# Will this change to a Trainium2 kernel pass its check?

The kernel runs 3 model parts in a row (aimv2, helium, llama1b) on the 8 cores of one Trainium2 chip. It is written with Tile and Bass and kept as a source tree under src/, which a build step joins into one file. The check builds it, runs it in the instruction-level simulator with the race detector on, and compares the outputs with a reference. The source before the change passes.

## The change

~~~diff
--- a/src/aimv2/front.py
+++ b/src/aimv2/front.py
@@ -1,13 +1,13 @@
 from src.aimv2 import attend, norm, qkv
 from src.common import pe
 def run(nc, A, L, W, R):
-    norm.gains(nc, A, L, W)
-    pe.warm(nc, A, L, 9)
+    pe.warm(nc, A, L, 13)
     factors = [norm.factor(nc, A, L, W, i) for i in range(4)]
     turned, hT = {}, {}
     def turn(i):
         turned[i] = norm.turn(nc, A, L, W, R, i, norm.rows(nc, A, L, i, factors[i]))
     turn(0)
+    norm.gains(nc, A, L, W)
     pe.warm(nc, A, L, 2)
     turn(1)
     hT[0] = norm.gain(nc, A, L, R, 0, turned[0])
--- a/src/aimv2/loads.py
+++ b/src/aimv2/loads.py
@@ -7,7 +7,7 @@
     x, ident = ins["aimv2_x"], slice(0, 128)
     W.load("consts", table[:, ident], part=A["consts"][:, ident], key="ident", queue=nc.scalar)
     for i in range(4):
-        W.load("a_x", x[config.rows_of(i):config.rows_of(i) + 128, :], part=A["a_x"][:, i, :], key=("a_x", i))
+        W.load("a_x", x[config.rows_of(i):config.rows_of(i) + 128, :], part=A["a_x"][:, i, :], key=("a_x", i), queue=nc.scalar if i % 2 else None)
     for c, g in enumerate(("aimv2_g_a", "aimv2_g_m")):
         W.load("a_g2", ins[g][:].rearrange("(p k) -> p k", k=8), part=A["a_g2"][:, c, :], key=("a_g2", c), queue=nc.scalar)
     for name in ("k", "q", "v"):
--- a/src/aimv2/mlp.py
+++ b/src/aimv2/mlp.py
@@ -22,11 +22,11 @@
         L.dve.last(A[f"a_hid{c}"], A[f"a_sil{c}"])
         L.act.last(A[f"a_sil{c}"])
         L.pe.last(A[f"a_hmT{c}"])
-def down(nc, A, L, R, name):
+def down(nc, A, L, R, name, banks):
     c, first, count = config.PARTS[name]
     w = config.PIECES[c][1]
     n = 64 // w
-    for j in range(count // n):
+    for j in banks:
         bank = R.take(nc.tensor)
         for i in range(n):
             last = pe.group(nc, A.f32(bank)[:, i * 8 * w:(i + 1) * 8 * w],
@@ -34,5 +34,5 @@
         at = L.pe.up(last)
         out = A[f"a_yp{name}"][:, :, j * n:(j + 1) * n, :].rearrange("p s c t -> p c s t")
         evac.leave(nc, A, L, R, "dve" if j % 2 else "act", bank, at, out, A.f32(bank).rearrange("p (c s t) -> p c s t", c=n, s=8))
-    L.ends(A, act=f"a_yp{name}", dve=f"a_yp{name}")
+        L.ends(A, **{"dve" if j % 2 else "act": f"a_yp{name}"})
 
--- a/src/aimv2/norm.py
+++ b/src/aimv2/norm.py
@@ -4,7 +4,7 @@
 ALU = mybir.AluOpType
 def gains(nc, A, L, W):
     W.hold(nc.vector, ("a_g2", 0), ("a_g2", 1))
-    L.dve.up(nc.vector.tensor_copy(out=A["a_g"][:, :, :], in_=A["a_g2"][:, :, :]))
+    L.dve.hold(nc.vector, L.dve.up(nc.vector.tensor_copy(out=A["a_g"][:, :, :], in_=A["a_g2"][:, :, :])))
     L.dve.last(A["a_g2"])
 def factor(nc, A, L, W, i):
     ss = A["a_ss"][:, i:i + 1]
--- a/src/aimv2/stages.py
+++ b/src/aimv2/stages.py
@@ -41,14 +41,13 @@
         L.ends(A, pe="a_wo a_mixS a_sq ones consts", act="a_xrT a_x1 a_sq a_rs eps", dve="a_xrT a_x1 a_xg a_g a_rs")
     for c in range(3):
         K.X.move(K.A[f"a_hmT{c}"][:, :, :, :], K.A[f"a_hm{c}"][:, :, :], repeat="R p k t -> S p R k t")
-    K.resume("last", h_loads.raw("v"), h_loads.output(0, 1, 2))
     with K.section("helium_fold_q") as (nc, A, L, W, R):
         fold.gains(nc, A, L, W)
         fold.chunks(nc, A, L, W, "q", range(6))
         L.ends(A, dve="h_g2 h_g")
         angles.turn(nc, A, L, R)
         pe.warm(nc, A, L, 20)
-def up(K, c, folds):
+def up(K, c, folds, *more):
     with K.section(f"aimv2_up{c}") as (nc, A, L, W, R):
         if c == 2:
             nc.scalar.preload_act_table_set("silu_and_others")
@@ -56,18 +55,23 @@
             hidden.up(nc, A, L, R, c, m)
             for name, ks in folds[m]:
                 fold.chunks(nc, A, L, W, name, ks)
+            if m == 0 and more:
+                L.pe.hold(nc.sync, 1)
+                for load in more:
+                    load(nc, A, W, K.ins)
         if c:
             nc.scalar.preload_act_table_set(norms.TABLES)
         L.ends(A, pe="a_wg a_wu")
-def down(K, name, folds=()):
+def down(K, name, banks=(0, 1), folds=()):
     c, _, count = config.PARTS[name]
     with K.section(f"aimv2_down{name}") as (nc, A, L, W, R):
-        hidden.down(nc, A, L, R, name)
+        hidden.down(nc, A, L, R, name, banks)
         for what, ks in folds:
             fold.chunks(nc, A, L, W, what, ks)
         L.ends(A, pe=f"a_wd a_hid{c}")
-    K.X.move(K.A[f"a_rp{name}"][:, :, :, :], K.A[f"a_yp{name}"][:, :, :, :].rearrange("p s k t -> p (s k t)"), "parts",
-             rearrange="R p (S k t) -> S p R k t", sizes=dict(R=8, S=8, k=count, t=config.PIECES[c][1]))
+    if banks[-1] == 1:
+        K.X.move(K.A[f"a_rp{name}"][:, :, :, :], K.A[f"a_yp{name}"][:, :, :, :].rearrange("p s k t -> p (s k t)"), "parts",
+                 rearrange="R p (S k t) -> S p R k t", sizes=dict(R=8, S=8, k=count, t=config.PIECES[c][1]))
 def close(K, c):
     names = [name for name, (piece, _, _) in config.PARTS.items() if piece == c]
     with K.section(f"aimv2_close{c}") as (nc, A, L, W, R):
--- a/src/common/norms.py
+++ b/src/common/norms.py
@@ -4,14 +4,14 @@
 TABLES = "natural_log_exp_and_others"
 EPS = {1e-5: 0, 1e-6: 1}
 def constants(nc, A, L):
+    L.dve.hold(nc.tensor, L.dve.up(nc.vector.memset(A["zeros"][:, :], 0.0)))
+    L.dve.last(A["zeros"])
     for value, c in EPS.items():
         L.pool.up(nc.gpsimd.memset(A["eps"][:, c:c + 1], value))
     L.pool.up(nc.gpsimd.memset(A["ones"][:, :], 1.0))
-    L.pool.up(nc.gpsimd.memset(A["zeros"][:, :], 0.0))
     L.pool.up(nc.gpsimd.memset(A["row1"][:, :], 1.0))
-    L.pool.last(A["eps"], A["ones"], A["zeros"], A["row1"])
+    L.pool.last(A["eps"], A["ones"], A["row1"])
     L.pool.hold(nc.scalar, L.pool.n)
-    L.pool.hold(nc.tensor, L.pool.n)
 def root(nc, A, L, sums, out, n, eps):
     rows = sums.shape[0]
     a = L.act.up(nc.scalar.activation(out=out, in_=sums, func=ACT.Ln, scale=1.0 / n, bias=A["eps"][0:rows, EPS[eps]:EPS[eps] + 1]))
--- a/src/helium/qkv.py
+++ b/src/helium/qkv.py
@@ -10,27 +10,26 @@
         out = A.f32(bank)[:, c * w:(c + 1) * w].rearrange("p (i r t) -> p r i t", r=8, t=16)
         last = pe.group(nc, out, ((A[name][:, k, at:at + 128], y[:, :, k, :].rearrange("p r (i t) -> p r i t", t=16)) for k in range(8)))
     return bank, L.pe.up(last)
-def first(nc, A, L, R, part):
-    cs = rope.tables(nc, A, L, R, part, rope.factors(nc, A, L, R, part))
+def factors(nc, A, L, R, part):
+    rope.tables(nc, A, L, R, part, rope.factors(nc, A, L, R, part))
+    L.ends(A, dve=f"h_csT h_csr{part} h_rs{part}")
+def keys(nc, A, L, R, part):
     bank, n = product(nc, A, L, R, part, 0)
-    L.dve.hold(nc.vector, cs)
-    d = rope.products(nc, A, L, part, bank, n, 0, 2)
+    rope.products(nc, A, L, part, bank, n, 0, 2)
     R.free(bank, L.dve)
-    L.ends(A, pe="h_fq h_fk", dve=f"h_csT h_csr{part}")
-    return d
-def second(nc, A, L, R, part, d=0):
+    L.ends(A, pe=f"a_yT{part} h_fq h_fk", dve=f"h_csr{part} h_qc{part}")
+def values(nc, A, L, R, part):
     w = 128 * (1 + part)
     bank, n = product(nc, A, L, R, part, 2)
-    rope.sums(nc, A, L, R, part, 0, 2, d)
-    L.dve.hold(nc.vector, d)
-    d = rope.products(nc, A, L, part, bank, n, 2, 3)
-    v = A[f"h_vb{part}"][:, :]
-    n = L.dve.up(nc.vector.tensor_tensor(out=v, in0=A.f32(bank)[:, w:2 * w], in1=A[f"h_rs{part}"][:, :], op=ALU.mult))
+    rope.products(nc, A, L, part, bank, n, 2, 3)
+    L.dve.up(nc.vector.tensor_tensor(out=A[f"h_vb{part}"][:, :], in0=A.f32(bank)[:, w:2 * w], in1=A[f"h_rs{part}"][:, :], op=ALU.mult))
     R.free(bank, L.dve)
-    rope.sums(nc, A, L, R, part, 2, 3, d)
-    L.dve.hold(nc.tensor, n)
+    L.ends(A, pe=f"a_yT{part} h_fq h_fv", dve=f"h_rs{part} h_csr{part} h_qc{part} h_vb{part}")
+def sums(nc, A, L, R, part):
+    v = A[f"h_vb{part}"]
+    for a, b in ((0, 2), (2, 3)):
+        rope.sums(nc, A, L, R, part, a, b, 0)
     evac.turned(nc, A, L, R, "act", [v[:, i * 128:(i + 1) * 128] for i in range(1 + part)], consts.get(A, "ident"),
                 128, 128, A["h_v"][:, part:2 * part + 1, :], "p (i e) -> p i e", e=128)
-    L.ends(A, pe=f"a_yT{part} h_fq h_fv h_qc{part} h_vb{part} consts", act="h_qr h_v",
-           dve=f"h_rs{part} h_csr{part} h_qc{part} h_vb{part}")
+    L.ends(A, pe=f"h_qc{part} h_vb{part} consts", act="h_qr h_v")
 
--- a/src/helium/stages.py
+++ b/src/helium/stages.py
@@ -6,16 +6,18 @@
     with K.section("helium_scout") as (nc, A, L, W, R):
         scouting.run(nc, A, L, R)
     K.X.move(K.A["h_scoutA"][:, :, :, :], K.A["h_scout"][:, :, :], repeat="R p h t -> S p R h t")
-def project(K, p):
-    with K.section(f"helium_qkv{p}") as (nc, A, L, W, R):
-        qkv.second(nc, A, L, R, p, qkv.first(nc, A, L, R, p))
-def project_first(K):
-    with K.section("helium_kq1") as (nc, A, L, W, R):
-        qkv.first(nc, A, L, R, 1)
-        L.ends(A, pe="a_yT1", dve="h_rs1 h_qc1")
-def project_second(K):
-    with K.section("helium_qv1") as (nc, A, L, W, R):
-        qkv.second(nc, A, L, R, 1)
+def factors(K, p):
+    with K.section(f"helium_factors{p}") as (nc, A, L, W, R):
+        qkv.factors(nc, A, L, R, p)
+def keys(K, p):
+    with K.section(f"helium_keys{p}") as (nc, A, L, W, R):
+        qkv.keys(nc, A, L, R, p)
+def values(K, p):
+    with K.section(f"helium_values{p}") as (nc, A, L, W, R):
+        qkv.values(nc, A, L, R, p)
+def sums(K, p):
+    with K.section(f"helium_sums{p}") as (nc, A, L, W, R):
+        qkv.sums(nc, A, L, R, p)
 def touch(K):
     with K.section("helium_touch") as (nc, A, L, W, R):
         scouting.touch(nc, A, L)
--- a/src/llama1b/project.py
+++ b/src/llama1b/project.py
@@ -13,16 +13,18 @@
     L.dve.up(nc.vector.tensor_reduce(out=A["l_s16"][:, :], in_=A["l_sq"][:, :, :].rearrange("p j b -> p b j"), axis=X, op=ALU.add))
     L.ends(A, act="h_x3A l_sq", dve="h_x3A l_h l_g l_sq l_s16")
 def run(nc, A, L, R):
-    other = R.take(nc.tensor)
+    bank, other = R.keep(R.take(nc.tensor)), R.take(nc.tensor)
+    def product(name, first, width):
+        return pe.group(nc, A.f32(bank)[0:16, first:first + width], ((A["l_h"][:, j, :], A[name][:, j, :]) for j in range(16)))
+    product("l_wk", 256, 64)
+    product("l_wv", 320, 64)
     ss = A.f32(other)[0:16, 0:1]
     n = L.pe.up(nc.tensor.matmul(ss, A["l_s16"][:, :], A["l_ones"][:, :], start=True, stop=True))
+    L.pe.up(product("l_wq", 0, 256))
     L.pe.hold(nc.scalar, n)
-    n = norms.root(nc, A, L, ss, A["l_rs"][:, :], 2048, config.EPS)
+    norms.root(nc, A, L, ss, A["l_rs"][:, :], 2048, config.EPS)
     R.free(other, L.act)
-    bank = R.take(nc.tensor)
-    for name, cols in (("l_wk", slice(256, 320)), ("l_wv", slice(320, 384)), ("l_wq", slice(0, 256))):
-        last = pe.group(nc, A.f32(bank)[0:16, cols], ((A["l_h"][:, j, :], A[name][:, j, :]) for j in range(16)))
-    q = L.pe.up(last)
+    L.pe.last(A.banks[bank])
     L.ends(A, pe="l_h l_wq l_wk l_wv l_s16 l_ones", act="l_rs eps")
-    return bank, q, n
+    return bank
 
--- a/src/llama1b/rope.py
+++ b/src/llama1b/rope.py
@@ -2,9 +2,7 @@
 from src.common import consts, evac
 from src.llama1b import config
 ALU = mybir.AluOpType
-def turn(nc, A, L, R, bank, q, rs):
-    L.pe.hold(nc.vector, q)
-    L.act.hold(nc.vector, rs)
+def turn(nc, A, L, R, bank):
     psum, a, b = A.f32(bank)[0:16, :], A["l_a"], A["l_b"]
     x = psum[:, 0:320].rearrange("p (h c e) -> p h c e", h=5, c=2)
     def table(name, c):
--- a/src/llama1b/stages.py
+++ b/src/llama1b/stages.py
@@ -22,7 +22,10 @@
         L.dve.hold(nc.gpsimd, 1)
 def project(K):
     with K.section("llama1b_project") as (nc, A, L, W, R):
-        rope.turn(nc, A, L, R, *projections.run(nc, A, L, R))
+        K.held = projections.run(nc, A, L, R)
+def turn(K):
+    with K.section("llama1b_rope") as (nc, A, L, W, R):
+        rope.turn(nc, A, L, R, K.held)
 def place(K):
     with K.section("llama1b_place") as (nc, A, L, W, R):
         rope.place(nc, A, L, R)
--- a/src/schedule.py
+++ b/src/schedule.py
@@ -13,66 +13,76 @@
     with K.exchanges():
         aimv2.attention(K)
         aimv2.output(K)
-        aimv2.up(K, 0, ((("q", (6,)),), (("q", (7,)),), (("k", (0, 1)),)))
-        aimv2.down(K, "0", (("k", (2, 3)),))
+        aimv2.up(K, 0, ((("q", (6,)),), (("q", (7,)),), (("k", (0, 1)),)), h_loads.raw("v"), h_loads.output(0, 1, 2))
+        aimv2.down(K, "0", folds=(("k", (2, 3)),))
         K.resume("parts", h_loads.output(3), l_loads.weights("k", "v"))
         aimv2.up(K, 1, ((("k", (4, 5, 6)),), (("k", (7,)), ("v", (0, 1))), (("v", (2, 3, 4)),)))
         aimv2.close(K, 0)
-        aimv2.down(K, "10")
+        aimv2.down(K, "10", (0,))
         aimv2.factor(K, 0)
-        aimv2.down(K, "11", (("v", (5, 6, 7)),))
+        aimv2.down(K, "10", (1,))
+        aimv2.down(K, "11", folds=(("v", (5, 6, 7)),))
         helium.touch(K)
         K.resume("parts", l_loads.weights("q"))
         aimv2.up(K, 2, ((), (), ()))
         helium.scout(K)
         aimv2.close(K, 1)
-        aimv2.down(K, "2")
+        aimv2.down(K, "2", (0,))
         aimv2.factor(K, 1)
+        aimv2.down(K, "2", (1,))
         llama.tables(K)
         helium.residual(K, (0,))
         helium.answer(K)
         K.resume("last", l_loads.cache("K"), l_loads.cache("V"), l_loads.output)
-        helium.project(K, 0)
+        helium.factors(K, 0)
+        helium.keys(K, 0)
+        helium.values(K, 0)
+        helium.factors(K, 1)
+        helium.sums(K, 0)
+        helium.keys(K, 1)
         helium.scores(K, 0)
+        helium.values(K, 1)
+        llama.gain(K)
+        llama.project(K)
         helium.divide(K, 0)
         helium.turn_weights(K, 0)
         helium.mix(K, 0)
-        helium.project_first(K)
-        llama.gain(K)
+        llama.turn(K)
+        llama.pairs(K, "K", (0,))
+        llama.keys(K, range(0, 4))
+        helium.sums(K, 1)
+        aimv2.close(K, 2)
+        llama.place(K)
+        llama.pairs(K, "K", (1,))
+        llama.keys(K, range(4, 8))
+        llama.scores(K)
+        helium.scores(K, 1)
         helium.send(K, 0)
-        llama.project(K)
-        helium.project_second(K)
-        llama.pairs(K, "K")
-        llama.keys(K, range(0, 8))
-        llama.place(K)
-        llama.scores(K)
-        for i in (1, 2):
-            helium.scores(K, i)
+        llama.exponents(K)
         helium.divide(K, 1)
+        helium.scores(K, 2)
+        llama.divide(K)
         helium.turn_weights(K, 1)
-        llama.exponents(K)
-        helium.divide(K, 2)
-        llama.pairs(K, "V", (0,))
-        llama.divide(K)
+        llama.turn_weights(K)
         helium.mix(K, 1)
         helium.send(K, 1)
+        for c in (0, 1):
+            llama.pairs(K, "V", (c,))
+        helium.divide(K, 2)
+        llama.mix(K)
         helium.turn_weights(K, 2)
-        llama.turn_weights(K)
-        llama.pairs(K, "V", (1,))
         helium.mix(K, 2)
         helium.send(K, 2)
-        llama.mix(K)
-        aimv2.close(K, 2)
+        llama.output(K)
         helium.residual(K, (1, 2))
-        llama.output(K)
         helium.output(K, 0)
+        store_block(K, outs, 0, 2)
         aimv2.rows(K)
         for c in range(3):
             aimv2.result(K, c)
         for i in range(4):
             rows = slice(i * 128, (i + 1) * 128)
             store(K, outs[0][rows, :], K.A["a_y0A"][:, i, :])
-        store_block(K, outs, 0, 2)
         helium.output(K, 1)
         helium.output(K, 2)
         store_block(K, outs, 1)
~~~

## Review

The change moves norm.gains in src/aimv2/front.py behind turn(0) and adds a vector hold inside it, in the norm.py hunk. This read starts from that hunk: which engine reads a_g, which waits does norm.gain take, and which counts do factor, rows and turn return?

~~~text
$ cat -n src/aimv2/norm.py | sed -n '1,60p'
1	from concourse import mybir
2	from src.aimv2 import config
3	from src.common import consts, norms, pe
4	ALU = mybir.AluOpType
5	def gains(nc, A, L, W):
6	    W.hold(nc.vector, ("a_g2", 0), ("a_g2", 1))
7	    L.dve.up(nc.vector.tensor_copy(out=A["a_g"][:, :, :], in_=A["a_g2"][:, :, :]))
8	    L.dve.last(A["a_g2"])
9	def factor(nc, A, L, W, i):
10	    ss = A["a_ss"][:, i:i + 1]
11	    W.hold(nc.scalar, ("a_x", i))
12	    L.act.hold(nc.scalar, norms.square_sum(nc, L, A["a_x"][:, i, :], A["a_junk"][:, :], ss))
13	    return norms.root(nc, A, L, ss, A["a_ss"][:, 4 + i:5 + i], 1024, config.EPS)
14	def rows(nc, A, L, i, at):
15	    L.act.hold(nc.vector, at)
16	    return norms.scale_rows(nc, L, A["a_hs"][:, i, :], A["a_x"][:, i, :], A["a_ss"][:, 4 + i:5 + i])
17	def turn(nc, A, L, W, R, i, at):
18	    W.hold(nc.tensor, "ident")
19	    L.dve.hold(nc.tensor, at)
20	    banks = []
21	    for g in range(2):
22	        bank = R.take(nc.tensor)
23	        last = pe.turn(nc, [A.f32(bank)[:, k * 128:(k + 1) * 128] for k in range(4)],
24	                       [A["a_hs"][:, i, 4 * g + k::8] for k in range(4)], consts.get(A, "ident"))
25	        banks.append((bank, L.pe.up(last)))
26	    return banks
27	def gain(nc, A, L, R, i, banks):
28	    for g, (bank, at) in enumerate(banks):
29	        L.pe.hold(nc.vector, at)
30	        ks = slice(4 * g, 4 * g + 4)
31	        n = L.dve.up(nc.vector.tensor_tensor(out=A["a_hT"][:, ks, i * 128:(i + 1) * 128],
32	                                             in0=A.f32(bank).rearrange("p (k t) -> p k t", k=4),
33	                                             in1=A["a_g"][:, 0, ks].unsqueeze(2).to_broadcast((128, 4, 128)), op=ALU.mult))
34	        R.free(bank, L.dve)
35	    return n
~~~

norm.py showed that a_g is written on nc.vector at line 7 and read on nc.vector at line 33, while factor waits per key ("a_x", i) on nc.scalar at line 11. The loads hunk moves odd a_x loads to another queue. Where are the classes and methods behind W, L, hold, last, ends, take, keep and resume defined?

~~~text
$ grep -rnE '^\s*(class |def (load|hold|last|ends|up|take|free|keep|resume|section|exchanges|move|warm|group|store\w*)\b)' src
src/aimv2/stages.py:51:def up(K, c, folds):
src/aimv2/mlp.py:6:def up(nc, A, L, R, c, m):
src/schedule.py:82:def store(K, out, src):
src/schedule.py:85:def store_block(K, outs, i, parts=1):
src/common/kit.py:4:class Kit:
src/common/kit.py:14:    def exchanges(self):
src/common/kit.py:18:    def warm(self, count):
src/common/kit.py:21:    def resume(self, group, *loads):
src/common/kit.py:29:    def section(self, name):
src/common/arena.py:9:class Arena:
src/common/stream.py:1:class Stream:
src/common/stream.py:8:    def load(self, name, src, part=None, key=None, queue=None):
src/common/stream.py:22:    def hold(self, engine, *keys):
src/common/lanes.py:2:class Lane:
src/common/lanes.py:5:    def up(self, ins, by=1):
src/common/lanes.py:9:    def hold(self, engine, n):
src/common/lanes.py:13:    def last(self, *tensors):
src/common/lanes.py:15:class Lanes:
src/common/lanes.py:22:    def ends(self, A, **names):
src/common/lanes.py:27:    def section(self, name):
src/common/ring.py:1:class Ring:
src/common/ring.py:6:    def take(self, engine):
src/common/ring.py:15:    def keep(self, bank):
src/common/ring.py:18:    def free(self, bank, lane):
src/common/exchange.py:10:class Exchange:
src/common/exchange.py:17:    def move(self, out, src, group="last", **pattern):
src/common/pe.py:2:def group(nc, out, pairs):
src/common/pe.py:11:def warm(nc, A, L, count):
src/build.py:43:class Module:
src/build.py:158:def load(name):
src/llama1b/loads.py:6:    def load(nc, A, W, ins):
src/llama1b/loads.py:13:    def load(nc, A, W, ins):
src/helium/loads.py:6:    def load(nc, A, W, ins):
src/helium/loads.py:17:    def load(nc, A, W, ins):
~~~

The definitions lie in src/common: stream.py, lanes.py, ring.py, kit.py, exchange.py, arena.py and pe.py. What do the lines of lanes.py that name sem, wait, self., ends, del, yield or last hold?

~~~text
$ grep -rnE 'sem|wait|self\.|ends|del |yield|last' src/common/lanes.py
4:        self.home, self.sem, self.n, self.seen = home, home.tc.alloc_semaphore(name), 0, {}
6:        ins.then_inc(self.sem, by)
7:        self.n += by
8:        return self.n
10:        if n > self.seen.get(engine.engine, 0):
11:            engine.wait_ge(self.sem, n)
12:            self.seen[engine.engine] = n
13:    def last(self, *tensors):
14:        self.home.done.setdefault((self.sem, self.n), []).extend(t[:] for t in tensors)
17:        self.tc, self.done = tc, None
18:        self.pe, self.act, self.dve, self.pool = (Lane(self, n) for n in ("pe", "act", "dve", "pool"))
19:        self.loads = [Lane(self, f"load{i}") for i in range(loads)]
21:        return (nc.vector, self.dve) if on == "dve" else (nc.scalar, self.act)
22:    def ends(self, A, **names):
25:                getattr(self, lane).last(*(A[name] for name in text.split()))
28:        lanes = [self.pe, self.act, self.dve, self.pool, *self.loads]
31:        self.done = {}
32:        with self.tc.tile_critical(name=name, done=self.done):
33:            yield
36:                    self.done.setdefault((lane.sem, lane.n), [])
37:        self.done = None
~~~

The definitions list placed load and hold in src/common/stream.py lines 8 and 22. The loads hunk gives two a_x loads nc.scalar as queue and up gets loads in mid-section. Which semaphore does each load raise, and how does hold count it?

~~~text
$ cat -n src/common/stream.py | sed -n '1,50p'
1	class Stream:
2	    def __init__(self, nc, A, lanes):
3	        self.nc, self.A, self.lanes = nc, A, lanes
4	        self.at, self.ticket, self.past, self.sent, self.depth = 0, {}, set(), [], len(lanes.loads)
5	    def open(self):
6	        self.past |= set(self.ticket)
7	        self.ticket, self.sent = {}, []
8	    def load(self, name, src, part=None, key=None, queue=None):
9	        engine = queue or self.nc.sync
10	        lane = self.lanes.loads[self.at % len(self.lanes.loads)]
11	        self.at += 1
12	        if lane.n:
13	            lane.hold(engine, lane.n)
14	        if len(self.sent) >= self.depth:
15	            before, n = self.sent[-self.depth]
16	            before.hold(engine, n)
17	        dst = self.A[name][:] if part is None else part
18	        lane.up(engine.dma_start(out=dst, in_=src), 16)
19	        self.sent.append((lane, lane.n))
20	        self.ticket[key or name] = (lane, lane.n)
21	        lane.last(self.A[name])
22	    def hold(self, engine, *keys):
23	        for key in keys:
24	            assert key in self.ticket or key in self.past, key
25	            if key in self.ticket:
26	                lane, n = self.ticket[key]
27	                lane.hold(engine, n)
~~~

The definitions list placed resume and section in src/common/kit.py lines 21 and 29. The stages hunk replaces K.resume by loads called inside up after L.pe.hold(nc.sync, 1). What does resume wait for before it issues loads, and what does section do at its ends?

~~~text
$ cat -n src/common/kit.py | sed -n '1,60p'
1	from contextlib import contextmanager
2	from concourse.mybir import EngineType as E
3	from src.common import arena, consts, exchange, lanes, pe, ring, stream
4	class Kit:
5	    def __init__(self, tc, ins, tables, received):
6	        self.tc, self.nc, self.ins, self.received = tc, tc.nc, ins, received
7	        self.A = arena.Arena(self.nc)
8	        self.A.plan(*tables)
9	        self.table = self.nc.inline_tensor(consts.table(), "consts")
10	        self.L = lanes.Lanes(tc, 12)
11	        self.W, self.R = stream.Stream(self.nc, self.A, self.L), ring.Ring(self.A, range(7))
12	        self.X, self.pid, self.held = None, None, None
13	    @contextmanager
14	    def exchanges(self):
15	        ordered = {E.PE, E.DVE, E.Pool, E.SP}
16	        with self.tc.manual_schedule(engines=ordered), exchange.opened(self.tc, [self.A[n][:] for n in self.received], 28) as self.X:
17	            yield
18	    def warm(self, count):
19	        with self.section("warm") as (nc, A, L, W, R):
20	            pe.warm(nc, A, L, count)
21	    def resume(self, group, *loads):
22	        self.X.settle(group)
23	        with self.section("resume") as (nc, A, L, W, R):
24	            L.pool.hold(nc.sync, L.pool.up(nc.gpsimd.memset(A["tick"][:, :], 0.0)))
25	            L.pool.last(A["tick"])
26	            for load in loads:
27	                load(nc, A, W, self.ins)
28	    @contextmanager
29	    def section(self, name):
30	        with self.L.section(name):
31	            self.W.open()
32	            self.R.open()
33	            self.A.ready.clear()
34	            yield self.nc, self.A, self.L, self.W, self.R
~~~

stream.py: each load takes the next of twelve lanes, so queue alone differs and keys carry their own lane and count; kit.py: resume settles an exchange and holds a pool memset first. From the norms.py and project.py hunks: who reads ones, row1 and zeros without the lost pool hold, and who sets or reads K.held and kept banks?

~~~text
$ grep -rnE 'constants\(|"ones"|"row1"|"zeros"|\.held|keep|banks\b|front\.run|kept|"tick"' src
src/aimv2/stages.py:14:        norms.constants(nc, A, L)
src/aimv2/stages.py:15:        cache.constants(nc, A, L)
src/aimv2/stages.py:25:        front.run(nc, A, L, W, R)
src/aimv2/norm.py:20:    banks = []
src/aimv2/norm.py:25:        banks.append((bank, L.pe.up(last)))
src/aimv2/norm.py:26:    return banks
src/aimv2/norm.py:27:def gain(nc, A, L, R, i, banks):
src/aimv2/norm.py:28:    for g, (bank, at) in enumerate(banks):
src/aimv2/output.py:33:    c = L.pe.up(pe.group(nc, s, ((A["ones"][:, :], sq[:, k, :]) for k in range(8))))
src/aimv2/mlp.py:8:    banks = []
src/aimv2/mlp.py:12:        banks.append((bank, L.pe.up(pe.group(nc, out, ((A[name][:, k, at:at + w], hT[:, :, k, :]) for k in range(8))))))
src/aimv2/mlp.py:14:    L.pe.hold(nc.scalar, banks[0][1])
src/aimv2/mlp.py:15:    s = L.act.up(nc.scalar.activation(out=sil, in_=A.f32(banks[0][0])[0:w, 0:n], func=ACT.Silu))
src/aimv2/mlp.py:16:    R.free(banks[0][0], L.act)
src/aimv2/mlp.py:17:    L.pe.hold(nc.vector, banks[1][1])
src/aimv2/mlp.py:19:    L.dve.up(nc.vector.tensor_tensor(out=A[f"a_hid{c}"][0:w, m, :], in0=sil, in1=A.f32(banks[1][0])[0:w, 0:n], op=ALU.mult))
src/aimv2/mlp.py:20:    R.free(banks[1][0], L.dve)
src/aimv2/close.py:28:    L.pe.hold(nc.scalar, L.pe.up(pe.group(nc, s, ((A["ones"][:, 0:1], sq[:, k, :]) for k in range(8)))))
src/aimv2/front.py:14:    first = qkv.banks(nc, R)
src/aimv2/front.py:23:    second = qkv.banks(nc, R)
src/aimv2/attend.py:12:    L.dve.last(A.banks[bank])
src/aimv2/qkv.py:4:def banks(nc, R):
src/common/kit.py:12:        self.X, self.pid, self.held = None, None, None
src/common/kit.py:24:            L.pool.hold(nc.sync, L.pool.up(nc.gpsimd.memset(A["tick"][:, :], 0.0)))
src/common/kit.py:25:            L.pool.last(A["tick"])
src/common/arena.py:12:        self.banks = [nc.alloc_psum_tensor(f"bank{i}", (128, 512), F32) for i in range(8)]
src/common/arena.py:33:        return self.banks[b][:, :]
src/common/arena.py:35:        return self.banks[b][:, :].bitcast(BF)
src/common/consts.py:12:TENSORS = [("consts", (128, TOTAL), BF), ("pick", (128, PICK), BF), ("ones", (128, 128), BF), ("zeros", (128, 128), BF),
src/common/consts.py:13:           ("row1", (1, 128), F32), ("eps", (128, 2), F32), ("tick", (1, 1), F32)]
src/common/ring.py:2:    def __init__(self, A, banks):
src/common/ring.py:3:        self.A, self.banks, self.at, self.credit, self.kept = A, banks, 0, {}, set()
src/common/ring.py:7:        while self.banks[self.at % len(self.banks)] in self.kept:
src/common/ring.py:9:        bank = self.banks[self.at % len(self.banks)]
src/common/ring.py:15:    def keep(self, bank):
src/common/ring.py:16:        self.kept.add(bank)
src/common/ring.py:19:        self.kept.discard(bank)
src/common/ring.py:21:        lane.last(self.A.banks[bank])
src/common/pe.py:12:    zeros = A["zeros"]
src/common/pe.py:17:    L.pe.last(zeros, A.banks[SPARE])
(70 lines in all)
~~~

The grep showed norms.constants called at src/aimv2/stages.py line 14, front.run at line 25, and ring.py skipping kept banks at line 7; its output stopped before helium and llama1b, so K.held stays unshown there. Which sections hold constants, warm, loads and front.run, and what surrounds the removed resume?

~~~text
$ cat -n src/aimv2/stages.py | sed -n '1,60p'
1	from src.aimv2 import close as closing
2	from src.aimv2 import config, front, loads
3	from src.aimv2 import mlp as hidden
4	from src.aimv2 import output as projection
5	from src.common import norms, pe
6	from src.helium import angles, fold
7	from src.helium import loads as h_loads
8	from src.llama1b import cache
9	from src.llama1b import loads as l_loads
10	def attention(K):
11	    with K.section("aimv2_attention") as (nc, A, L, W, R):
12	        nc.scalar.preload_act_table_set(norms.TABLES)
13	        loads.first(nc, A, W, K.ins, K.table)
14	        norms.constants(nc, A, L)
15	        cache.constants(nc, A, L)
16	        loads.output(nc, A, W, K.ins, 0)
17	        K.pid = nc.sync.partition_id()
18	        loads.second(nc, A, W, K.ins, K.pid)
19	        loads.output(nc, A, W, K.ins, 1)
20	        loads.third(nc, A, W, K.ins, K.table)
21	        h_loads.small(nc, A, W, K.ins)
22	        l_loads.small(nc, A, W, K.ins)
23	        loads.choice(nc, A, W, K.table, K.pid)
24	        h_loads.raw("q", (0,))(nc, A, W, K.ins)
25	        front.run(nc, A, L, W, R)
26	    K.X.move(K.A["a_mixS"][:, :, :], K.A["a_mixT"][:, :], "mix", rearrange="R e (S t) -> S e R t", sizes=dict(R=8, S=8, t=64))
27	def output(K):
28	    K.resume("mix", h_loads.raw("q", (1,)), h_loads.raw("k"), loads.fourth)
29	    with K.section("helium_twice") as (nc, A, L, W, R):
30	        angles.twice(nc, A, L, W)
31	    K.warm(12)
32	    with K.section("aimv2_output") as (nc, A, L, W, R):
33	        n = projection.residual(nc, A, L, W, R)
34	        for g in range(2):
35	            s = projection.project(nc, A, L, R, g, n)
36	        pe.warm(nc, A, L, 2)
37	        n = projection.factor(nc, A, L, R, A["a_sq"], A["a_rs"][:, :], s, 1024, config.EPS)
38	        for c in range(3):
39	            projection.spread(nc, A, L, c, n)
40	        nc.scalar.preload_act_table_set("silu_and_others")
41	        L.ends(A, pe="a_wo a_mixS a_sq ones consts", act="a_xrT a_x1 a_sq a_rs eps", dve="a_xrT a_x1 a_xg a_g a_rs")
42	    for c in range(3):
43	        K.X.move(K.A[f"a_hmT{c}"][:, :, :, :], K.A[f"a_hm{c}"][:, :, :], repeat="R p k t -> S p R k t")
44	    K.resume("last", h_loads.raw("v"), h_loads.output(0, 1, 2))
45	    with K.section("helium_fold_q") as (nc, A, L, W, R):
46	        fold.gains(nc, A, L, W)
47	        fold.chunks(nc, A, L, W, "q", range(6))
48	        L.ends(A, dve="h_g2 h_g")
49	        angles.turn(nc, A, L, R)
50	        pe.warm(nc, A, L, 20)
51	def up(K, c, folds):
52	    with K.section(f"aimv2_up{c}") as (nc, A, L, W, R):
53	        if c == 2:
54	            nc.scalar.preload_act_table_set("silu_and_others")
55	        for m in range(3):
56	            hidden.up(nc, A, L, R, c, m)
57	            for name, ks in folds[m]:
58	                fold.chunks(nc, A, L, W, name, ks)
59	        if c:
60	            nc.scalar.preload_act_table_set(norms.TABLES)
~~~

stages.py: loads.first, constants and front.run share section aimv2_attention, lines 11-25; the earlier aimv2 lines name ones only at output.py 33 and close.py 28, in other sections. Following front.run: does any norm.gain precede the moved norm.gains?

~~~text
$ cat -n src/aimv2/front.py | sed -n '1,50p'
1	from src.aimv2 import attend, norm, qkv
2	from src.common import pe
3	def run(nc, A, L, W, R):
4	    norm.gains(nc, A, L, W)
5	    pe.warm(nc, A, L, 9)
6	    factors = [norm.factor(nc, A, L, W, i) for i in range(4)]
7	    turned, hT = {}, {}
8	    def turn(i):
9	        turned[i] = norm.turn(nc, A, L, W, R, i, norm.rows(nc, A, L, i, factors[i]))
10	    turn(0)
11	    pe.warm(nc, A, L, 2)
12	    turn(1)
13	    hT[0] = norm.gain(nc, A, L, R, 0, turned[0])
14	    first = qkv.banks(nc, R)
15	    qkv.block(nc, A, L, W, first, 0, "kqv", hT[0])
16	    turn(2)
17	    hT[1] = norm.gain(nc, A, L, R, 1, turned[1])
18	    at = qkv.block(nc, A, L, W, first, 1, "kqv", hT[1])
19	    for name in "kqv":
20	        qkv.leave(nc, A, L, R, first, 0, name, "act", at)
21	    turn(3)
22	    hT[2] = norm.gain(nc, A, L, R, 2, turned[2])
23	    second = qkv.banks(nc, R)
24	    qkv.block(nc, A, L, W, second, 2, "kqv", hT[2])
25	    hT[3] = norm.gain(nc, A, L, R, 3, turned[3])
26	    at = qkv.block(nc, A, L, W, second, 3, "kq", hT[3])
27	    qkv.leave(nc, A, L, R, second, 1, "k", "dve", at)
28	    qkv.leave(nc, A, L, R, second, 1, "q", "act", at)
29	    s = {i: attend.scores(nc, A, L, R, i) for i in (0, 1)}
30	    e = {i: attend.exponents(nc, A, L, R, i, *s[i]) for i in (0, 1)}
31	    at = qkv.block(nc, A, L, W, second, 3, "v", 0)
32	    qkv.leave(nc, A, L, R, second, 1, "v", "act", at)
33	    s |= {i: attend.scores(nc, A, L, R, i) for i in (2, 3)}
34	    mix, m, c = {}, {}, {}
35	    def mixed(i):
36	        if i % 2 == 0:
37	            mix[i // 2] = R.take(nc.tensor)
38	        m[i] = attend.mix(nc, A, L, i, mix[i // 2], c[i])
39	    for i in range(4):
40	        d = attend.divide(nc, A, L, i, e[i])
41	        if i + 2 < 4:
42	            e[i + 2] = attend.exponents(nc, A, L, R, i + 2, *s[i + 2])
43	        c[i] = attend.turn(nc, A, L, R, i, d, "dve" if i == 3 else "act")
44	        if i:
45	            mixed(i - 1)
46	        pe.warm(nc, A, L, 1)
47	    attend.hand_over(nc, A, L, R, 0, mix[0], m[1])
48	    mixed(3)
49	    attend.hand_over(nc, A, L, R, 1, mix[1], m[3])
50	    L.dve.last(A["a_mixT"])
~~~

front.py: the first norm.gain is line 13 after turn(1), so the moved copy still precedes every reader in that file, and its new hold waits on nc.vector. Hazards left: banks (0, 1) covering PARTS, the kept llama bank against helium sections, and settle. What do PARTS, keep, free, credit and settle lines say?

~~~text
$ grep -rnE '(PARTS|PIECES) =|\.held|R\.keep|kept|credit|settle|groups?\b.*=|wait|l_a"|"row1"|"h_cs|h_vb|h_qc|"h_rs|f"h_csr' src
src/aimv2/stages.py:86:    K.X.settle("parts")
src/aimv2/config.py:4:PIECES = ((0, 16), (16, 32), (48, 16))
src/aimv2/config.py:5:PARTS = {"0": (0, 0, 8), "10": (1, 0, 4), "11": (1, 4, 4), "2": (2, 0, 8)}
src/common/kit.py:12:        self.X, self.pid, self.held = None, None, None
src/common/kit.py:22:        self.X.settle(group)
src/common/lanes.py:11:            engine.wait_ge(self.sem, n)
src/common/consts.py:13:           ("row1", (1, 128), F32), ("eps", (128, 2), F32), ("tick", (1, 1), F32)]
src/common/layout.py:8:     ("h_qc0", "h_vb0", "h_qc1", "h_vb1", "h_qr", "h_p0", "h_p1", "h_p2", "l_pT", "l_dg", "l_vx", "l_M", "l_kn", "l_a", "l_b")),
src/common/layout.py:10:    (("a_wg", "a_wu", "a_wd"), ("l_V20", "l_V21", "l_qk", "l_v", "h_rs1", "h_csr1"), ("l_y2",)),
src/common/layout.py:12:    (("h_cs", "h_cs2"), ("h_rs0", "h_csr0", "s_qc", "s_qr", "s_vb", "s_v", "s_p", "s_pT", "s_stat")),
src/common/ring.py:3:        self.A, self.banks, self.at, self.credit, self.kept = A, banks, 0, {}, set()
src/common/ring.py:5:        self.credit = {}
src/common/ring.py:7:        while self.banks[self.at % len(self.banks)] in self.kept:
src/common/ring.py:11:        if bank in self.credit:
src/common/ring.py:12:            lane, n = self.credit.pop(bank)
src/common/ring.py:16:        self.kept.add(bank)
src/common/ring.py:19:        self.kept.discard(bank)
src/common/ring.py:20:        self.credit[bank] = (lane, lane.n)
src/common/exchange.py:13:        self.groups, self.arms = {}, (self.slot(), [])
src/common/exchange.py:17:    def move(self, out, src, group="last", **pattern):
src/common/exchange.py:21:        self.handle.wait_inc(arrived, inc, acquire=[out])
src/common/exchange.py:23:    def settle(self, group):
src/common/exchange.py:25:        self.handle.wait_inc(read, self.tc.nc.gpsimd.remote_dma_broadcast_local_sem_inc * len(sources),
src/common/exchange.py:38:                self.handle.wait_inc(arrived, total, acquire=[out])
src/common/exchange.py:43:                self.settle(group)
src/common/exchange.py:48:            self.handle.wait_inc(read, engines(rank) * len(sources), acquire_for_writing=sources, block_collective=True)
src/common/exchange.py:51:    with tc.collective(replica_groups=GROUPS, shared_outs=outs, sems=count) as handle:
src/common/norms.py:11:    L.pool.up(nc.gpsimd.memset(A["row1"][:, :], 1.0))
src/common/norms.py:12:    L.pool.last(A["eps"], A["ones"], A["zeros"], A["row1"])
src/llama1b/stages.py:31:        K.held = scoring.run(nc, A, L, R)
src/llama1b/stages.py:34:        scoring.exponents(nc, A, L, R, *K.held)
src/llama1b/rope.py:8:    psum, a, b = A.f32(bank)[0:16, :], A["l_a"], A["l_b"]
src/llama1b/plan.py:9:    ("l_ones", (128, 1), F32), ("l_rs", (16, 1), F32), ("l_a", (16, 5, 2, 32), F32), ("l_b", (16, 5, 2, 32), F32),
src/llama1b/scores.py:7:    new, old = R.keep(R.take(nc.tensor)), R.keep(R.take(nc.tensor))
src/helium/stages.py:15:        L.ends(A, pe="a_yT1", dve="h_rs1 h_qc1")
src/helium/angles.py:3:    W.hold(nc.gpsimd, ("h_cs", 0), ("h_cs", 1))
src/helium/angles.py:4:    L.pool.up(nc.gpsimd.tensor_copy(out=A["h_cs2"][:, :, :, :, :], in_=A["h_cs"][:, :, :, :].unsqueeze(4).to_broadcast((128, 2, 3, 64, 2))))
src/helium/angles.py:5:    L.pool.last(A["h_cs"], A["h_cs2"])
src/helium/angles.py:8:        evac.turned(nc, A, L, R, "act", [A["h_cs2"][:, c, i, :, :].rearrange("p e two -> p (e two)") for i in range(3)],
src/helium/angles.py:9:                    consts.get(A, "ident"), 128, 128, A["h_csT"][:, c, :].rearrange("p (t i) -> p i t", i=3), "p (i t) -> p i t", i=3)
(61 lines in all)
~~~

PARTS and PIECES give two banks for every part: 8 over 64/16, 4 over 64/32, so banks (0, 1) cover them. layout.py lines 8 to 12 place helium and llama1b tiles over earlier ones. For the new section order, which tiles share bytes, in which order of tenancy?

~~~text
$ cat -n src/common/layout.py | sed -n '1,50p'
1	REGIONS = (
2	    (("a_x", "a_hs", "a_hT", "a_wq", "a_wk", "a_wv", "a_qT", "a_kT", "a_v", "a_mixT"),
3	     ("a_sil0", "a_sil1", "a_sil2", "a_hid0", "a_hid1", "a_hid2", "l_K2", "l_V", "l_wq", "l_wk", "l_wv")),
4	    (("a_p",), ("a_yp0", "a_yp2"), ("a_rows0", "a_rows2")),
5	    (("a_pT",), ("a_yp10", "a_yp11"), ("a_rows1",)),
6	    (("a_wo",), ("l_KT", "l_wo")),
7	    (("h_wq", "h_wk", "h_wv"),
8	     ("h_qc0", "h_vb0", "h_qc1", "h_vb1", "h_qr", "h_p0", "h_p1", "h_p2", "l_pT", "l_dg", "l_vx", "l_M", "l_kn", "l_a", "l_b")),
9	    (("l_K",), ("h_pT1", "h_pT2", "l_p")),
10	    (("a_wg", "a_wu", "a_wd"), ("l_V20", "l_V21", "l_qk", "l_v", "h_rs1", "h_csr1"), ("l_y2",)),
11	    (("a_x1", "a_xg"), ("l_yp",)),
12	    (("h_cs", "h_cs2"), ("h_rs0", "h_csr0", "s_qc", "s_qr", "s_vb", "s_v", "s_p", "s_pT", "s_stat")),
13	)
~~~

Layout closes tenancy in part: l_K leaves before h_pT1 and l_p by the printed schedule order. The removed resume also dropped X.settle of group last. In exchange.py, what did that settle wait for, and can later settles or semaphore slots miss it?

~~~text
$ cat -n src/common/exchange.py | sed -n '1,56p'
1	from contextlib import contextmanager
2	from concourse.mybir import EngineType as E
3	from concourse.replica_groups import get_cc_xor_peer_info
4	GROUPS = [list(range(8))]
5	NODE = 128
6	def peer(core, distance):
7	    return get_cc_xor_peer_info(core, distance)
8	def engines(rank):
9	    return bin(peer(rank, rank).peer_dma_mask).count("1")
10	class Exchange:
11	    def __init__(self, tc, handle):
12	        self.tc, self.handle, self.used = tc, handle, 0
13	        self.groups, self.arms = {}, (self.slot(), [])
14	    def slot(self):
15	        self.used += 1
16	        return self.handle.sems[self.used - 1]
17	    def move(self, out, src, group="last", **pattern):
18	        arrived = self.slot()
19	        read, sources = self.groups.get(group) or self.groups.setdefault(group, (self.slot(), []))
20	        inc = self.handle.remote_dma_broadcast_einops(out, src, remote_sem=arrived, local_sem=read, **pattern)
21	        self.handle.wait_inc(arrived, inc, acquire=[out])
22	        sources.append(src)
23	    def settle(self, group):
24	        read, sources = self.groups[group]
25	        self.handle.wait_inc(read, self.tc.nc.gpsimd.remote_dma_broadcast_local_sem_inc * len(sources),
26	                             acquire_for_writing=list(sources), block_collective=True)
27	        sources.clear()
28	    def to_first(self, out, pairs):
29	        arrived, (read, sent) = self.slot(), self.arms
30	        total = sum(engines(r) * len(pairs(r)) for r in range(8))
31	        for arm in self.tc.SwitchCoreId([E.Pool], n=NODE):
32	            rank = arm.logical % 8
33	            to = peer(arm.logical, rank)
34	            for dst, src in pairs(rank):
35	                self.handle.remote_dma(dst, src, remote_sem=arrived, local_sem=read, pid=to.peer_pid,
36	                                       routing_id=to.peer_routing_id, dma_engine_mask=to.peer_dma_mask)
37	            if rank == 0:
38	                self.handle.wait_inc(arrived, total, acquire=[out])
39	        sent.append(pairs)
40	    def close(self):
41	        for group, (_, sources) in self.groups.items():
42	            if sources:
43	                self.settle(group)
44	        read, sent = self.arms
45	        for arm in self.tc.SwitchCoreId([E.Pool], n=NODE):
46	            rank = arm.logical % 8
47	            sources = [src for pairs in sent for _, src in pairs(rank)]
48	            self.handle.wait_inc(read, engines(rank) * len(sources), acquire_for_writing=sources, block_collective=True)
49	@contextmanager
50	def opened(tc, outs, count):
51	    with tc.collective(replica_groups=GROUPS, shared_outs=outs, sems=count) as handle:
52	        exchange = Exchange(tc, handle)
53	        yield exchange
54	        exchange.close()
~~~

exchange.py: settle counts the group's sources so far and clears them, so the later settle of last takes over the a_hm sources. Following the split calls llama.pairs and llama.keys around llama.place in schedule.py: which halves of l_K2 and l_KT do pairs, keys and place touch, and does rope.turn free its bank?

~~~text
$ grep -rnE 'l_kn|l_K2|l_KT|l_K"|l_K\b|def (pairs|keys|place|turn|gain)|R\.free\(bank|l_rs|K2|V2' src/llama1b
src/llama1b/stages.py:7:def pairs(K, which, halves=(0, 1)):
src/llama1b/stages.py:11:def keys(K, which):
src/llama1b/stages.py:19:def gain(K):
src/llama1b/stages.py:26:def place(K):
src/llama1b/stages.py:38:def turn_weights(K):
src/llama1b/mix.py:2:def turn(nc, A, L, R):
src/llama1b/mix.py:12:        values = A[f"l_V2{a // 4}"][:, a % 4, :, :, :]
src/llama1b/mix.py:22:    R.free(bank, L.dve)
src/llama1b/mix.py:23:    R.free(bank, L.act)
src/llama1b/mix.py:24:    L.ends(A, pe="l_V20 l_V21 l_pT l_vx l_dg", act="l_M", dve="l_M")
src/llama1b/project.py:7:def gain(nc, A, L):
src/llama1b/project.py:20:    n = norms.root(nc, A, L, ss, A["l_rs"][:, :], 2048, config.EPS)
src/llama1b/project.py:26:    L.ends(A, pe="l_h l_wq l_wk l_wv l_s16 l_ones", act="l_rs eps")
src/llama1b/rope.py:5:def turn(nc, A, L, R, bank, q, rs):
src/llama1b/rope.py:13:        L.dve.up(nc.vector.scalar_tensor_tensor(out=a[:, :, c, :], in0=x[:, :, c, :], scalar=A["l_rs"][:, :], in1=table("l_cos", c),
src/llama1b/rope.py:15:        n = L.dve.up(nc.vector.scalar_tensor_tensor(out=b[:, :, c, :], in0=x[:, :, 1 - c, :], scalar=A["l_rs"][:, :],
src/llama1b/rope.py:17:    v = L.dve.up(nc.vector.tensor_scalar(out=A["l_v"][:, :], in0=psum[:, 320:384], scalar1=A["l_rs"][:, :], scalar2=None, op0=ALU.mult))
src/llama1b/rope.py:18:    R.free(bank, L.dve)
src/llama1b/rope.py:22:    L.ends(A, dve="l_a l_b l_rs l_cos l_sin l_qk l_v")
src/llama1b/rope.py:23:def place(nc, A, L, R):
src/llama1b/rope.py:40:        L.dve.up(nc.vector.tensor_copy(out=A["l_kn"][64 * par:64 * par + 64, :], in_=ps[:, 64 + par:80:2]))
src/llama1b/rope.py:41:    R.free(bank, L.dve)
src/llama1b/rope.py:45:    L.dve.last(A["l_Q"], A["l_kn"])
src/llama1b/plan.py:6:    ("l_K", (128, 16, 4, 64), BF), ("l_V", (128, 16, 4, 64), BF), ("l_K2", (128, 8, 4, 2, 64), BF), ("l_V20", (128, 4, 4, 2, 64), BF),
src/llama1b/plan.py:7:    ("l_V21", (128, 4, 4, 2, 64), BF),
src/llama1b/plan.py:8:    ("l_KT", (128, 8, 512), BF), ("l_h", (128, 16, 16), BF), ("l_sq", (128, 16, 16), F32), ("l_s16", (128, 16), F32),
src/llama1b/plan.py:9:    ("l_ones", (128, 1), F32), ("l_rs", (16, 1), F32), ("l_a", (16, 5, 2, 32), F32), ("l_b", (16, 5, 2, 32), F32),
src/llama1b/plan.py:10:    ("l_qk", (16, 5, 64), BF), ("l_v", (16, 64), BF), ("l_Q", (128, 8 * config.PITCH), BF), ("l_kn", (128, 8), BF),
src/llama1b/cache.py:13:def gains(nc, A, L, R):
src/llama1b/cache.py:19:def pairs(nc, A, L, W, which, c):
src/llama1b/cache.py:21:    out = A["l_K2"][:, 4 * c:4 * c + 4, :, :, :] if which == "K" else A[f"l_V2{c}"][:, :, :, :, :]
src/llama1b/cache.py:24:    L.dve.last(A["l_" + which], A["l_K2" if which == "K" else f"l_V2{c}"])
src/llama1b/cache.py:25:def turn(nc, A, L, R, a):
src/llama1b/cache.py:26:    evac.turned(nc, A, L, R, "act", [A["l_K2"][:, a, j, :, :].rearrange("p two e -> p (two e)") for j in range(4)],
src/llama1b/cache.py:27:                consts.get(A, "ident"), 128, 128, A["l_KT"][:, a, :])
src/llama1b/cache.py:28:    L.ends(A, pe="l_K2 consts", act="l_KT")
src/llama1b/scores.py:9:    pe.group(nc, A.f32(new)[0:64, 0:1], ((q[a], A["l_kn"][:, a:a + 1]) for a in range(8)))
src/llama1b/scores.py:10:    L.pe.up(pe.group(nc, A.f32(old)[0:64, :], ((q[a], A["l_KT"][:, a, :]) for a in range(8))))
src/llama1b/scores.py:11:    L.pe.last(A["l_Q"], A["l_kn"], A["l_KT"], A.banks[new], A.banks[old])
~~~

The last result answered it: cache.py line 21 makes half c fill l_K2 columns 4c to 4c+3, turn at lines 26-27 reads and writes index a alone, place writes l_Q and l_kn, and rope.py line 18 frees the kept bank. Still unread: attend, the helium rope bodies and Tile's own handling of section waits. Does the changed kernel pass?

## Verdict

1. The change moves norm.gains, splits the helium and llama sections, spreads loads and drops one settle.
2. a_g: the vector copy formerly preceded turn(0), so the PE wait in norm.gain covered it. It now follows turn(0), still ahead of the first gain (front.py line 13), and the new dve hold makes nc.vector wait for the copy before norm.py line 33 reads it. This risk weighs most and is closed.
3. Queue: stream.py gives each load the next of twelve lanes in rotation and files that lane and its count under the load's key, so norm.py line 11 still waits for its own a_x rows.
4. zeros: pe.warm reads it, and the tensor hold moves to dve with it. In aimv2, ones is read at output.py 33 and close.py 28, in other sections, after L.pool.last.
5. Kept bank: ring.py line 7 skips it and rope.py line 18 frees it; L.pe.last and act l_rs replace the two waits, likely honoured by Tile at section entry.
6. Layout: h_rs1 and h_csr1 follow a_wd's last use in down 2; h_pT1 and l_p follow pairs K; h_wv is loaded and folded before h_qc0.
7. Parts: two banks each (8/4, 4/2), so the move follows bank 1. keys 0-3 need half 0 (cache.py 21, 26).
8. settle("last") later counts the a_hm sources too (exchange.py 23-27).
9. Open: the bodies of helium rope and Tile's same-engine waits across sections were not read; likely sound.

Forecast: passes.

## The check

~~~text
tile_stack_aimv2_helium_llama1b.py: 47 modules, 1538 lines
Relative error of output 0 in the simulator: 3.955e-03
Relative error of output 1 in the simulator: 6.253e-03
Relative error of output 2 in the simulator: 7.592e-03
1 passed
~~~

## What the pass rests on

The check answered that the changed kernel passes. The choice falls on the new dve hold on nc.vector in norm.gains, between the copy into a_g and the read in norm.gain. Following scale_rows and square_sum from norm.py: do their bodies wait on dve on nc.vector, so that another wait would cover the copy?

~~~text
$ cat -n src/common/norms.py | sed -n '1,50p'
1	from concourse import mybir
2	ALU = mybir.AluOpType
3	ACT = mybir.ActivationFunctionType
4	TABLES = "natural_log_exp_and_others"
5	EPS = {1e-5: 0, 1e-6: 1}
6	def constants(nc, A, L):
7	    L.dve.hold(nc.tensor, L.dve.up(nc.vector.memset(A["zeros"][:, :], 0.0)))
8	    L.dve.last(A["zeros"])
9	    for value, c in EPS.items():
10	        L.pool.up(nc.gpsimd.memset(A["eps"][:, c:c + 1], value))
11	    L.pool.up(nc.gpsimd.memset(A["ones"][:, :], 1.0))
12	    L.pool.up(nc.gpsimd.memset(A["row1"][:, :], 1.0))
13	    L.pool.last(A["eps"], A["ones"], A["row1"])
14	    L.pool.hold(nc.scalar, L.pool.n)
15	def root(nc, A, L, sums, out, n, eps):
16	    rows = sums.shape[0]
17	    a = L.act.up(nc.scalar.activation(out=out, in_=sums, func=ACT.Ln, scale=1.0 / n, bias=A["eps"][0:rows, EPS[eps]:EPS[eps] + 1]))
18	    L.act.hold(nc.scalar, a)
19	    return L.act.up(nc.scalar.activation(out=out, in_=out, func=ACT.Exp, scale=-0.5))
20	def square_sum(nc, L, x, junk, out):
21	    return L.act.up(nc.scalar.activation(out=junk, in_=x, func=ACT.Square, accum_out=out))
22	def scale_rows(nc, L, out, x, factor):
23	    return L.dve.up(nc.vector.tensor_scalar(out=out, in0=x, scalar1=factor, scalar2=None, op0=ALU.mult))
~~~

The other side is the race detector: following the name RaceCondition, where do the docs define what orders two instructions of one engine, and does a same-engine wait matter to it?

~~~text
$ grep -rnE 'RaceCondition|same.engine|race detect|in.order|pipelin' docs
(library or docs, not printed)
~~~

norms.py line 23 has no dve wait on nc.vector. The vector page in docs/trainium-docs/engines/02-vector-engine.md, lines 325 to 354, reports measured cases on trn2, in the default relaxed ordering mode, of stale reads between two consecutive vector instructions with no semaphore between them; a semaphore, one intervening vector instruction or the strict ordering setting removed them. It also models which instructions are held until the earlier ones end. Which pairs count as held?

~~~text
$ cat -n docs/trainium-docs/engines/02-vector-engine.md | sed -n '313,362p'
(library or docs, not printed)
~~~

The vector page, lines 331 to 354, models a held instruction by start quadrants; by that model rows of 128 likely hold nothing here. Open: does the race detector treat an intervening vector instruction, here scale_rows of turn(1), as an order between copy and reader? Where do the libraries state that?

~~~text
$ grep -rnE 'RaceCondition|[Rr]ace detector.*(engine|order|pipelin)|same.engine.*(race|order|depend)' lib/concourse
(library or docs, not printed)
~~~

The grep pointed to lib/concourse/race_detector.pyi, lines 41 to 141, which declares the error names, and lines of other files that did not decide the question. What do the declarations in race_detector.pyi say about which instructions of one engine count as ordered?

~~~text
$ cat -n lib/concourse/race_detector.pyi | sed -n '40,119p'
(library or docs, not printed)
~~~

The lines read of race_detector.pyi declare the error classes, an engine clock and the detector, and do not show which same-engine pairs it accepts. The chain is: scale_rows for block 0, then the a_g copy, and PE waits for the first of the two. Does removing the hold in norm.gains, and nothing else, make the check report the a_g pair?

The dve hold on nc.vector in norm.gains makes the copy into a_g finish before norm.gain reads a_g on the same engine. The old front placed the copy ahead of scale_rows for block 0, so the wait through PE covered it. Now the copy follows those rows, and the PE count that gain(0) awaits proves the rows complete, not the copy. Without the hold, the read of a_g in norm.gain is unordered after its write, likely a RaceCondition.

~~~diff
--- a/src/aimv2/norm.py
+++ b/src/aimv2/norm.py
@@ -4,7 +4,7 @@
 ALU = mybir.AluOpType
 def gains(nc, A, L, W):
     W.hold(nc.vector, ("a_g2", 0), ("a_g2", 1))
-    L.dve.hold(nc.vector, L.dve.up(nc.vector.tensor_copy(out=A["a_g"][:, :, :], in_=A["a_g2"][:, :, :])))
+    L.dve.up(nc.vector.tensor_copy(out=A["a_g"][:, :, :], in_=A["a_g2"][:, :, :]))
     L.dve.last(A["a_g2"])
 def factor(nc, A, L, W, i):
     ss = A["a_ss"][:, i:i + 1]
~~~

The build likely succeeds and the simulator stops with a RaceCondition between the tensor_copy writing a_g at norm.py line 7 and the tensor_tensor reading a_g in norm.gain, both on the vector engine, in aimv2_attention.

~~~text
tile_stack_aimv2_helium_llama1b.py: 47 modules, 1538 lines
E   concourse.bass_interp.WorkerRaceCondition: Worker process crashed during simulation: 1 (exit code 1), 2 (exit code 1), 3 (exit code 1), 4 (exit code 1), 5 (exit code 1), 6 (exit code 1), 7 (exit code 1), 8 (exit code 1)
E   Worker 1 raised bass_rust.RaceCondition: Single-core race (core 0)
E   READ(timed_kernel/a_g_182) without proper synchronization with prior op WRITE(timed_kernel/a_g_182) which is DVE instruction #3, but this READ is only synchronized with DVE instructions through #2.
E   Prior Instruction I-371 : DVE TensorCopy wait:S[load6]>=16 out=[dt.float32@timed_kernel/a_g_182_set:[[16, 128], [1, 16]]] in=[dt.bfloat16@timed_kernel/a_g2_181_set:[[16, 128], [1, 16]]]  update:S[dve]++1 layer=timed_kernel
E   Current Instruction I-386 : DVE TensorTensor wait:S[pe]>=2 out=[dt.bfloat16@timed_kernel/a_hT_96_set:[[4096, 128], [512, 4], [1, 128]]] in=[dt.float32@bank0_set:[[512, 128], [1, 512]], dt.float32@timed_kernel/a_g_182_set:[[16, 128], [1, 4], [0, 128]]] op=AluOpType.mult  update:S[dve]++1 layer=timed_kernel
E   Prior WRITE AP: PhysicalAccessPattern(ap=[[16, 128], [1, 16]], offset=0, dtype=dt.float32, dynamic_ap_info=None, memref='timed_kernel/a_g_182', memsetref='timed_kernel/a_g_182_set', shape_register=None, bass_ap=None)
E   Current READ AP: PhysicalAccessPattern(ap=[[16, 128], [1, 4], [0, 128]], offset=0, dtype=dt.float32, dynamic_ap_info=None, memref='timed_kernel/a_g_182', memsetref='timed_kernel/a_g_182_set', shape_register=None, bass_ap=None)
E   Shadow view of prior WRITE:31
E   Shadow view of current READ:70
E   Prior Instruction Traceback:
E     File "test_sim_stack_aimv2_helium_llama1b.py", line 1161, in test_tile_stack_aimv2_helium_llama1b
E       _rtest()
E     File "test_sim_stack_aimv2_helium_llama1b.py", line 867, in test_tile_stack_aimv2_helium_llama1b
E       _ret = tile_stack_aimv2_helium_llama1b_kernel(tc, ins, outs)
E     File "src/main.py:14, in tile_stack_aimv2_helium_llama1b_kernel
E       schedule__run(tc, ins, outs)
E     File "src/schedule.py:14, in schedule__run
E       aimv2_stages__attention(K)
E     File "src/aimv2/stages.py:25, in aimv2_stages__attention
E       aimv2_front__run(nc, A, L, W, R)
E     File "src/aimv2/front.py:10, in aimv2_front__run
E       aimv2_norm__gains(nc, A, L, W)
E     File "src/aimv2/norm.py:7, in aimv2_norm__gains
E       L.dve.up(nc.vector.tensor_copy(out=A["a_g"][:, :, :], in_=A["a_g2"][:, :, :]))
E   Current Instruction Traceback:
E     File "test_sim_stack_aimv2_helium_llama1b.py", line 1161, in test_tile_stack_aimv2_helium_llama1b
E       _rtest()
E     File "test_sim_stack_aimv2_helium_llama1b.py", line 867, in test_tile_stack_aimv2_helium_llama1b
E       _ret = tile_stack_aimv2_helium_llama1b_kernel(tc, ins, outs)
E     File "src/main.py:14, in tile_stack_aimv2_helium_llama1b_kernel
E       schedule__run(tc, ins, outs)
E     File "src/schedule.py:14, in schedule__run
E       aimv2_stages__attention(K)
E     File "src/aimv2/stages.py:25, in aimv2_stages__attention
E       aimv2_front__run(nc, A, L, W, R)
E     File "src/aimv2/front.py:13, in aimv2_front__run
E       hT[0] = aimv2_norm__gain(nc, A, L, R, 0, turned[0])
E     File "src/aimv2/norm.py:31, in aimv2_norm__gain
E       n = L.dve.up(nc.vector.tensor_tensor(out=A["a_hT"][:, ks, i * 128:(i + 1) * 128],
E   caused by RuntimeError: in instruction I-386: OpDebugInfo(OpDebugInfoData { op_name: None, tensorizer_id: None, filename: Some("tile_stack_aimv2_helium_llama1b.py"), lineno: Some(270), bass_funcname: Some("aimv2_norm__gain"), kernel_name: Some("test_tile_stack_aimv2_helium_llama1b:timed_kernel"), 
E   (The other workers' errors are in this exception's `raised`, and on stderr.)
1 failed
~~~

## Why

In src/aimv2/front.py the change moves norm.gains behind turn(0), so nc.vector issues the copy into a_g after scale_rows of block 0. The PE count that the first norm.gain awaits then stands for those rows, not for the copy. The added L.dve.hold on nc.vector in src/aimv2/norm.py line 7 makes that engine wait on semaphore dve for the copy. With just this hold removed, the run stopped with a RaceCondition: the copy was DVE instruction #3, the read of a_g was synchronized through #2. The runs do not isolate the other edits, such as the kept bank or the moved loads.

Across the original source and these two runs, the read of a_g in norm.gain held where the dve count awaited, directly or through PE, included the copy, and failed where it stopped one instruction short.

Read before the verdict: src/aimv2/norm.py:1-60, src/common/stream.py:1-50, src/common/kit.py:1-60, src/aimv2/stages.py:1-60, src/aimv2/front.py:1-50, src/common/layout.py:1-50, src/common/exchange.py:1-56.
